# Will this change to a Trainium2 kernel pass its check?

The kernel runs 3 model parts in a row (unet, mamba780, pythia1b) on the 8 cores of one Trainium2 chip. It is written with Tile and Bass and kept as a source tree under src/, which a build step joins into one file. The check builds it, runs it in the instruction-level simulator with the race detector on, and compares the outputs with a reference. The source before the change passes.

## The change

~~~diff
--- a/src/mamba/rows.py
+++ b/src/mamba/rows.py
@@ -51,7 +51,6 @@
     (eng.copy if WHO[x] == "a" else eng.tensor_copy)(dst, bank[:]).then_inc(copied(k, x)[0], 1)
 def partial_send(k, j):
     k.pool.wait_ge(k.sem("mg.r24"), 64)
-    k.pool.wait_ge(k.sem("pa.ac"), 1)
     for x in range(3 * j, 3 * j + 3):
         k.pool.wait_ge(*copied(k, x))
     src = k.sb["pb"][:, j] if j < 2 else k.sb["pb2"][:]
--- a/src/schedule.py
+++ b/src/schedule.py
@@ -27,7 +27,7 @@
     after_gather(k, 0, k.act)
     stream.issue_by(k.act, k.sem("w.mo"), mamba.output_loads(k))
     prep.dmas(k)
-    warm(k, 22, k.ps[7])
+    warm(k, 27, k.ps[7])
     conv.convolve1(k)
     after_gather(k, 0, k.sp)
     stream.issue(k, unet.L_C2, unet.taps(k, 2, TAPS) + q[:1])
@@ -36,7 +36,7 @@
     stream.issue(k, unet.L_K, key[:1] + q[1:] + key[1:])
     stream.issue_by(k.act, k.sem("w.v"), unet.value(k))
     stream.issue_by(k.act, k.sem("w.o"), unet.out(k))
-    warm(k, 20, k.ps[0])
+    warm(k, 25, k.ps[0])
     conv.convolve2(k)
     after_sends(k, 1, k.pool)
     stream.issue_by(k.pool, k.sem("w.qkv"), pythia.attention(k, "q"))
@@ -49,7 +49,7 @@
     stream.issue_by(k.pool, k.sem("w.qkv"), pythia.attention(k, "v"))
     prep.columns(k, k.ps[7])
     prep.diagonals(k)
-    warm(k, 18, k.ps[5])
+    warm(k, 24, k.ps[5])
     attention.run(k, p_prep.dmas)
     conv.send(k, 3, "gB")
     prep.gains(k)
@@ -148,7 +148,7 @@
 def pythia_layer(k):
     b = k.ps
     k.sp.wait_ge(k.sem("mo.xp"), 1)
-    k.sp.wait_ge(k.sem("mo.l"), 64)
+    k.sp.wait_ge(k.sem("mg.r24"), 64)
     stream.issue(k, pythia.L_PO, pythia.out(k) + pythia.down(k, 1))
     m_output.sum24(k, b[6])
     rows.partial_pe(k, 5, b[1], (k.sem("mg.t"), 3))
@@ -174,6 +174,7 @@
     k.pe.wait_ge(*rows.copied(k, 5))
     p_attention.scores(k, b[3], b[1])
     p_attention.softmax(k, b[1])
+    k.pool.wait_ge(*stream.loaded(k, pythia.L_DN1))
     for j in range(3):
         rows.partial_send(k, j)
     ffn.up(k, b[0], range(0, 4))
~~~

## Review

The diff drops the wait on pa.ac in partial_send, swaps mo.l for mg.r24 on the sp engine, adds a pool wait on L_DN1 and lengthens three warm calls. Who increments and who waits for pa.ac, mg.r24 and mo.l, and where are pb, pb2 and partial_send used?

~~~text
$ grep -rnE 'pa\.ac|mg\.r24|mo\.l"|"pb2?"|partial_send|L_DN1|L_PO\b' src
src/mamba/output.py:36:    here, sent = k.sem("mg.r24"), k.sem("mo.l")
src/mamba/output.py:45:    pe.wait_ge(k.sem("mg.r24"), 64)
src/mamba/output.py:51:    v.wait_ge(k.sem("mg.r24"), 64)
src/mamba/rows.py:49:    dst = (k.sb["pb"][:, j] if j < 2 else k.sb["pb2"][:])[:, 512 * n : 512 * n + 512]
src/mamba/rows.py:52:def partial_send(k, j):
src/mamba/rows.py:53:    k.pool.wait_ge(k.sem("mg.r24"), 64)
src/mamba/rows.py:54:    k.pool.wait_ge(k.sem("pa.ac"), 1)
src/mamba/rows.py:57:    src = k.sb["pb"][:, j] if j < 2 else k.sb["pb2"][:]
src/mamba/plan.py:11:PLAN += pack("UG", 0, [("rx", (ROWS, 3, CH), BF), ("r24", (96, 2, CH), BF), ("link", (P, 384), BF), ("put2", (P, 2, 128), BF), ("pb", (P, 2, CH), BF),
src/mamba/plan.py:30:PLAN += pack("UG", 12288, [("pb2", (P, CH), BF)])
src/pythia/output.py:6:from src.pythia.plan import L_DN0, L_DN1, L_PO
src/pythia/output.py:16:    pe.wait_ge(ring(k, L_PO), TURN * (L_PO // RING + 1))
src/pythia/output.py:21:    for load in (L_DN0, L_DN1):
src/pythia/plan.py:20:L_VP, L_UP0, L_UP1, L_DN0, L_PO, L_DN1 = range(MAMBA_LOADS, MAMBA_LOADS + 6)
src/pythia/attention.py:27:    a.activation(s["pe1"][:, 0 : PAST + 1], bank[0:TOK, 0 : PAST + 1], ACT.Exp, bias=mx[:, 0:1], accum_out=mx[:, 1:2]).then_inc(k.sem("pa.ac"), 1)
src/pythia/attention.py:28:    v.wait_ge(k.sem("pa.ac"), 1)
src/pythia/attention.py:36:    pe.wait_ge(k.sem("pa.ac"), 1)
src/schedule.py:151:    k.sp.wait_ge(k.sem("mo.l"), 64)
src/schedule.py:152:    stream.issue(k, pythia.L_PO, pythia.out(k) + pythia.down(k, 1))
src/schedule.py:178:        rows.partial_send(k, j)
src/schedule.py:225:        k.sp.wait_ge(*stream.loaded(k, pythia.L_DN1))
~~~

The grep placed mg.r24 waits at output.py:45,51 and rows.py:53, one pa.ac increment at attention.py:27, and both mg.r24 and mo.l named at output.py:36. Which engine and transfers increment each of those two semaphores, and what do they read and write?

~~~text
$ cat -n src/mamba/output.py | sed -n '1,75p'
1	from src.common.exchange import to_all
2	from src.common.kernel import ALU, AXIS, BF
3	from src.common.roots import by_act
4	from src.common.turn import columns, turn
5	from src.mamba.config import EPS, INNER, LAST
6	def residual_rows(k, bank_a, bank_b):
7	    s, a = k.sb, k.act
8	    wide, fold, x = bank_a[:].bitcast(BF), bank_b[:].bitcast(BF), s["xrow"]
9	    rows = columns(wide[0:LAST], 8) + columns(fold[0:LAST], 2)
10	    turn(k, [(dst, s["yT"][:, ch, 384 - LAST : 384]) for ch, dst in enumerate(rows)]).then_inc(k.sem("mo.xp"), 1)
11	    by = x[:, 0:1280].rearrange("p (r q) -> p r q", q=160)
12	    a.wait_ge(k.sem("mo.xp"), 1)
13	    a.copy(by[:, :, 0:128], wide[0:LAST, 0:1024].rearrange("p (r q) -> p r q", q=128))
14	    for h in range(2):
15	        a.copy(by[:, :, 128 + h : 160 : 2], fold[0:LAST, 128 * h : 128 * h + 128].rearrange("p (r c) -> p r c", r=8)).then_inc(k.sem("mo.x"), 1)
16	    a.wait_ge(k.sem("mo.x"), 2)
17	    a.copy(x[:, 1280:1536], x[:, 0:256]).then_inc(k.sem("mo.x"), 1)
18	def residual_turn(k, bank):
19	    s, pe, a, x = k.sb, k.pe, k.act, k.sb["xrow"]
20	    turned = bank[:].bitcast(BF)[:, 0 : 12 * LAST]
21	    pe.wait_ge(k.sem("mo.x"), 3)
22	    turn(k, zip(columns(turned, 12, LAST), columns(x[:], 12))).then_inc(k.sem("mo.xp"), 1)
23	    a.wait_ge(k.sem("mo.xp"), 2)
24	    a.copy(s["xres"][:].rearrange("p c t -> p (c t)"), turned).then_inc(k.sem("mo.x"), 1)
25	def partial24(k, bank):
26	    s, pe, a, p = k.sb, k.pe, k.act, k.pool
27	    pe.wait_ge(k.sem("w.mo"), 16 * 3)
28	    pe.wait_ge(k.sem("mg.t"), 1)
29	    for m in range(3):
30	        for n in range(3):
31	            mm = pe.matmul(bank[32 * n : 32 * n + 32, :], s["gT24"][:, m], s["wor"][:, m, 512 * n : 512 * n + 512], start=(m == 0), stop=(m == 2),
32	                           tile_position=(0, 32 * n))
33	    mm.then_inc(k.sem("mo.pe24"), 1)
34	    a.wait_ge(k.sem("mo.pe24"), 1)
35	    a.copy(s["p24"][:], bank[0:96, :]).then_inc(k.sem("mo.p24"), 1)
36	    here, sent = k.sem("mg.r24"), k.sem("mo.l")
37	    p.wait_ge(k.sem("mg.sq"), 1)
38	    to_all(k, s["ssg24"][:].unsqueeze(2), s["ssq"][128 - LAST : 128, 2:3], "R p i -> S p R i", here, sent)
39	    p.wait_ge(k.sem("mo.p24"), 1)
40	    for n in range(3):
41	        to_all(k, s["r24"][:, :, 512 * n : 512 * n + 512], s["p24"][32 * n : 32 * n + LAST, :], "R (h a) c -> S (R a) h c", here, sent, h=2)
42	def sum24(k, bank):
43	    s, pe, v, dv = k.sb, k.pe, k.dve, k.sem("mo.dv24")
44	    bank_s = bank[:, 12 * LAST : 13 * LAST]
45	    pe.wait_ge(k.sem("mg.r24"), 64)
46	    for ch in range(12):
47	        for h in range(2):
48	            mm = pe.matmul(bank[:, LAST * ch : LAST * ch + LAST], s["r24"][:, h, 128 * ch : 128 * ch + 128], s["pick"][0:96, 32 + 24 * h : 56 + 24 * h],
49	                           start=(h == 0), stop=(h == 1))
50	    mm.then_inc(k.sem("mo.pe24"), 1)
51	    v.wait_ge(k.sem("mg.r24"), 64)
52	    v.tensor_reduce(s["rs24"][:], s["ssg24"][:], AXIS.X, ALU.add).then_inc(dv, 1)
53	    v.wait_ge(dv, 1)
54	    v.tensor_scalar(s["dgs"][:], s["eye"][0:LAST, 0:LAST], s["rs24"][:], None, ALU.mult).then_inc(dv, 1)
55	    pe.wait_ge(dv, 2)
56	    pe.matmul(bank_s, s["ones_f"][0:LAST, :], s["dgs"][:]).then_inc(k.sem("mo.pe24"), 1)
57	    v.wait_ge(k.sem("mo.pe24"), 3)
58	    v.tensor_scalar(s["rsb"][:], bank_s, 1.0 / INNER, EPS, ALU.mult, ALU.add).then_inc(dv, 1)
59	    by_act(k, s["rsb"][:], dv, 3, k.sem("mo.rs"), 1)
60	    v.wait_ge(dv, 4)
61	    y = bank[:, 0 : 12 * LAST].rearrange("p (c t) -> p c t", t=LAST)
62	    v.tensor_tensor(s["xf"][:], y, s["rsb"][:].unsqueeze(1).to_broadcast([128, 12, LAST]), ALU.mult).then_inc(dv, 1)
63	    v.wait_ge(dv, 5)
64	    v.wait_ge(k.sem("mo.x"), 4)
65	    v.tensor_tensor(s["xT"][:, 0:12], s["xf"][:], s["xres"][:], ALU.add).then_inc(dv, 1)
~~~

The same grep put the changed sp wait at schedule.py:151 and partial_send at schedule.py:178. What stands before and after these on each engine, from the gather to the later exchanges?

~~~text
$ cat -n src/schedule.py | sed -n '100,179p'
100	    for x in range(5):
101	        m_conv.activate(k, x)
102	    ssd.link(k, b[7])
103	    proj.gate(k, b[6], 1, "mg.z", 1)
104	    gate.copy_z(k, 1, b[6])
105	    ssd.turn(k)
106	    ssd.values(k)
107	    k.pe.wait_ge(k.sem("mf.ac"), 16)
108	    proj.gate(k, b[6], 0, "mg.z", 2)
109	    gate.copy_z(k, 0, b[6])
110	    gate.silu(k, 2)
111	    k.pe.wait_ge(k.sem("mf.ac"), 18)
112	    ssd.states(k, b[7], b[0])
113	    for c in (1, 0):
114	        gate.silu(k, c)
115	    ssd.inside(k, 2, b[4])
116	    rows.spread(k, 0, b[1])
117	    rows.spread(k, 1, b[2])
118	    ssd.carried(k, 2, b[7])
119	    gate.gate(k, 2, b[4])
120	    ssd.inside(k, 1, b[5])
121	    ssd.carried_pe(k, 1, b[0])
122	    ssd.inside(k, 0, b[3])
123	    rows.spread(k, 2, b[1], (k.sem("mr.rx"), 1))
124	    gate.turn(k, 2, b[6])
125	    ssd.carried_dve(k, 1, b[0])
126	    m_output.partial24(k, b[7])
127	    k.pe.wait_ge(k.sem("mg.t"), 2)
128	    k.pe.wait_ge(k.sem("ms.dv"), 13)
129	    m_output.residual_rows(k, b[4], b[6])
130	    gate.gate(k, 1, b[5])
131	    rows.partial_pe(k, 0, b[7], (k.sem("mo.p24"), 1))
132	    rows.partial_pe(k, 1, b[5], (k.sem("mg.dv"), 2))
133	    p_prep.gains(k)
134	    rows.copy(k, 0, b[7])
135	    rows.copy(k, 1, b[5])
136	    m_output.residual_turn(k, b[0])
137	    gate.turn(k, 1, b[1])
138	    gate.gate(k, 0, b[3])
139	    rows.partial_pe(k, 2, b[4], (k.sem("mo.x"), 3))
140	    gate.turn(k, 0, b[2])
141	    rows.copy(k, 2, b[4])
142	    rows.squares_send(k)
143	    rows.partial_pe(k, 3, b[0], (k.sem("mo.x"), 4))
144	    rows.copy(k, 3, b[0])
145	    load_table(k, SQRT)
146	    rows.partial_pe(k, 4, b[3], (k.sem("mg.out"), 3))
147	    rows.copy(k, 4, b[3])
148	def pythia_layer(k):
149	    b = k.ps
150	    k.sp.wait_ge(k.sem("mo.xp"), 1)
151	    k.sp.wait_ge(k.sem("mo.l"), 64)
152	    stream.issue(k, pythia.L_PO, pythia.out(k) + pythia.down(k, 1))
153	    m_output.sum24(k, b[6])
154	    rows.partial_pe(k, 5, b[1], (k.sem("mg.t"), 3))
155	    rows.copy(k, 5, b[1])
156	    p_norm.mean(k, b[6][:, 312:336])
157	    rows.partial_pe(k, 6, b[2], (k.sem("mg.t"), 4))
158	    rows.copy(k, 6, b[2])
159	    rows.squares_scale(k)
160	    p_norm.variance(k, b[6][:, 336:360])
161	    load_table(k, EXP)
162	    rows.partial_pe(k, 7, b[7], rows.copied(k, 0))
163	    rows.partial_pe(k, 8, b[5], rows.copied(k, 1))
164	    p_norm.affine(k, 0, "ha")
165	    p_norm.affine(k, 1, "hm")
166	    p_output.begin(k)
167	    k.pe.wait_ge(*rows.copied(k, 2))
168	    for i, out in enumerate((b[4][:, 0:48], b[4][:, 48:96], b[6][:, 0:48])):
169	        p_qkv.project(k, i, out)
170	    rows.copy(k, 7, b[7])
171	    rows.copy(k, 8, b[5])
172	    k.pe.wait_ge(*rows.copied(k, 3))
173	    p_qkv.finish(k, b[4][:, 0:96], b[6][:, 0:48], b[0])
174	    k.pe.wait_ge(*rows.copied(k, 5))
175	    p_attention.scores(k, b[3], b[1])
176	    p_attention.softmax(k, b[1])
177	    for j in range(3):
178	        rows.partial_send(k, j)
179	    ffn.up(k, b[0], range(0, 4))
~~~

In output.py:36-41 mg.r24 is passed as the arrival semaphore and mo.l as the local one, for sends whose sources are p24 and ssq; schedule.py:149-152 gates the ring loads L_PO and down 1. Where do p24, ssq, pb, pb2 and r24 lie in the plan of memory?

~~~text
$ cat -n src/mamba/plan.py | sed -n '1,60p'
1	from concourse import bass
2	from src.common.arena import pack
3	from src.common.kernel import BF, F32, P
4	from src.mamba.config import BC, CH, CHUNKS, EXTRA, HEADS, LAST, MINE, ROWS, U, WIDTH
5	from src.unet.plan import LOADS as UNET_LOADS
6	KC = CHUNKS + EXTRA
7	PLAN = pack("CONST", 4096, [("tri", (P, 128), F32), ("ones_f", (P, 128), F32), ("mask4", (P, 512), BF), ("mask_f", (P, 512), F32)])
8	PLAN += pack("MW", 0, [("wub", (P, KC, WIDTH), BF), ("wz", (P, KC, MINE), BF), ("wdt", (P, KC, HEADS), BF)])
9	PLAN += pack("CONST", 1632, [("tri_bf", (P, 128), BF), ("dah", (P, 18), BF), ("dal", (P, 18), BF), ("gT24", (P, 3, 32), BF)])
10	PLAN += pack("MO", 0, [("wor", (P, 3, CH), BF)])
11	PLAN += pack("UG", 0, [("rx", (ROWS, 3, CH), BF), ("r24", (96, 2, CH), BF), ("link", (P, 384), BF), ("put2", (P, 2, 128), BF), ("pb", (P, 2, CH), BF),
12	                       ("ssg24", (LAST, 8), F32), ("ssr", (96, 8, 3), F32)])
13	PLAN += pack("UG", 9216, [("yb", (P, 3, 512), BF)])
14	PLAN += pack("UG", 15360, [("p24", (96, 512), BF)])
15	PLAN += pack("MA", 7680, [("rb", (P, 3, CH), BF)])
16	PLAN += pack("UA", 6400, [
17	    ("E", (P, 18, 128), BF), ("vald", (P, 3, MINE), BF), ("vald2", (P, 2, MINE), BF), ("S1", (P, MINE), BF), ("S2", (P, MINE), BF),
18	    ("ysum", (P, 2, MINE), F32)])
19	PLAN += pack("UA", 19456, [("wcol", (P, 10), BF), ("pick", (P, 80), BF)])
20	PLAN += pack("UA", 2560, [("xrow", (LAST, CH), BF), ("xres", (P, 12, LAST), BF)])
21	PLAN += pack("MA", 0, [("sq", (P, CHUNKS, 384), BF)])
22	PLAN += pack("MA", 0, [("sz", (P, 3, MINE), BF), ("mg", (P, 3, MINE), BF), ("gT", (P, 3, 384), BF), ("sqj", (P, MINE), BF)])
23	PLAN += pack("MA", 7680, [("Rb", (P, 384), F32), ("uS", (P, 5, 392), BF), ("valT", (P, 3, 384), BF), ("putT", (P, 384), BF), ("getT", (P, 384), BF)])
24	PLAN += pack("MA", 16992, [
25	    ("dg", (P, 20, 128), BF), ("dskip", (P, 3, 128), BF), ("mvrow", (17, 128), BF), ("trow", (4, 640), BF), ("brow3", (1, 18), BF),
26	    ("gcol", (P, 17), F32), ("tapc", (P, 20), F32), ("b18", (P, 18), F32), ("skc", (P, 3), F32), ("rst", (P, 3), F32),
27	    ("dx", (P, 18), F32), ("dl", (P, 18), F32), ("dt", (P, 18), F32), ("da", (P, 18), F32), ("na", (P, 6), F32), ("nrl", (P, 18), F32),
28	    ("tot", (P, 18), F32), ("er", (P, 18), F32), ("de", (P, 18), F32), ("et", (P, 18), F32), ("ssq", (P, 3), F32),
29	    ("rs", (96, 3), F32), ("rs24", (24, 1), F32), ("pickx", (P, 80), F32)])
30	PLAN += pack("UG", 12288, [("pb2", (P, CH), BF)])
31	PLAN += pack("MA", 16992, [("rxs", (96, 3, 512), BF)])
32	FIRST = UNET_LOADS
33	L_U, L_UX, L_BC, L_BCX, L_Z, L_ZX, L_KP = range(FIRST, FIRST + 7)
34	LOADS = FIRST + 7
35	def _rows(dst, src):
36	    by = src.rearrange("(r q) n -> r q n", q=160)
37	    return [(dst[:, 0:8], src.rearrange("(r q) n -> q r n", q=160)[0:128])] + [(dst[:, 8 + h], by[:, 128 + h : 160 : 2]) for h in range(2)]
38	def _extra(dst, src):
39	    last = src[1408:1440].rearrange("(c h) n -> c h n", h=2)
40	    return [(dst[:, 10], src[1280:1408]), (dst[0:96, 11], src[1440:1536]), (dst[0:16, 12:14], last)]
41	def loads(k):
42	    wub, w = k.sb["wub"], {x: k.ins[f"mamba780_w_{x}"] for x in "zu"}
43	    mine = w["u"][:, bass.ds(k.rank(k.sp) * MINE, MINE)]
44	    out = []
45	    for dst, src in ((wub[:, :, U:BC], mine), (wub[:, :, BC:WIDTH], w["u"][:, 3072:3328]), (k.sb["wz"], w["z"])):
46	        out += [_rows(dst, src[0:1280]), _extra(dst, src)]
47	    return out
48	def dt_loads(k):
49	    dst, src = k.sb["wdt"], k.ins["mamba780_w_dt"]
50	    return _rows(dst, src[0:1280]) + _extra(dst, src)
51	def output_loads(k):
52	    by = k.ins["mamba780_w_o"].rearrange("(m p) n -> p m n", p=128)
53	    return [(k.sb["wor"][:, m], by[:, m]) for m in range(3)]
54	def vectors(k):
55	    s, ins = k.sb, {x: k.ins[f"mamba780_{x}"] for x in ("g_a", "taps", "dt_bias", "a_log", "skip", "g_o")}
56	    g, r = ins["g_a"], s["mvrow"]
57	    by = g[0:1280].rearrange("(r q) -> r q", q=160)
58	    out = [(r[0:8, :], by[:, 0:128], False)]
59	    out += [(r[8 + h : 9 + h, :].rearrange("o (r c) -> o r c", r=8), by[:, 128 + h : 160 : 2].unsqueeze(0), True) for h in range(2)]
60	    out += [(r[10:11, :], g[1280:1408].unsqueeze(0), False), (r[11:12, 0:96], g[1440:1536].unsqueeze(0), False)]
~~~

plan.py:11 and plan.py:30 place pb and pb2 in a region UG, and pythia/plan.py:20 numbers the loads. Which tiles of the pythia part lie in which region, and where do the loads L_PO and L_DN1 land?

~~~text
$ cat -n src/pythia/plan.py | sed -n '1,60p'
1	from src.common.arena import pack
2	from src.common.kernel import BF, F32, P
3	from src.mamba.plan import L_KP, LOADS as MAMBA_LOADS
4	from src.pythia.config import CHUNKS, HEAD, NROWS, OWN, TOK, UP
5	PLAN = pack("PK", 0, [("kT", (P, 2, TOK, 128), BF), ("pwq", (P, CHUNKS, HEAD), BF), ("pwk", (P, CHUNKS, HEAD), BF), ("pwv", (P, CHUNKS, HEAD), BF),
6	                      ("vp", (P, TOK, HEAD), BF)])
7	PLAN += pack("MA", 0, [("kp", (P, TOK, HEAD), BF)])
8	PLAN += pack("UW", 0, [("wup", (P, CHUNKS, 128 * UP), BF)])
9	PLAN += [("wdown", (P, UP, 2048), BF, "MW", 0), ("pwo", (P, 2, 2048), BF, "MW", 32768)]
10	PLAN += pack("SPARE", 3584, [("prow", (NROWS, 128), BF), ("pcol", (P, NROWS), F32), ("rot", (64, 64), BF)])
11	PLAN += pack("UA", 1280, [("y2row", (TOK, 2048), BF)])
12	PLAN += pack("UA", 6400, [
13	    ("xT", (P, CHUNKS, TOK), BF), ("ha", (P, CHUNKS, TOK), BF), ("hm", (P, CHUNKS, TOK), BF), ("pgain", (P, 4, CHUNKS, TOK), BF), ("pt1", (P, CHUNKS, TOK), BF),
14	    ("xf", (P, OWN, TOK), F32), ("xsq", (P, OWN, TOK), BF), ("xh", (P, OWN, TOK), BF), ("rsb", (P, TOK), F32), ("lnm", (P, TOK), F32), ("lnr", (P, TOK), F32),
15	    ("dgs", (TOK, TOK), F32), ("qk", (P, 2, 2, TOK), BF), ("vT", (P, 2, TOK), F32), ("prod", (P, 2, TOK), F32), ("sS", (P, TOK), F32),
16	    ("pe1", (TOK, 130), BF), ("pT", (P, TOK), BF), ("dg2", (TOK, 2, TOK), F32), ("rp", (P, 2, TOK), F32), ("mixT", (P, 2, TOK), BF),
17	    ("upb", (P, UP, TOK), F32), ("hid", (P, UP, TOK), BF), ("eye8", (P, 128), BF)])
18	PLAN += pack("MA", 0, [("rv", (P, 8, 2 * TOK), F32), ("po", (P, CHUNKS, TOK), F32), ("ysl", (P, 2, TOK), F32),
19	                          ("y2s", (TOK, HEAD), BF), ("smx", (TOK, 4), F32)])
20	L_VP, L_UP0, L_UP1, L_DN0, L_PO, L_DN1 = range(MAMBA_LOADS, MAMBA_LOADS + 6)
21	def _thirds(dst, src, cuts):
22	    return [(dst[:, a:b], src[:, a:b]) for a, b in zip(cuts, cuts[1:])]
23	def _rows(x):
24	    return x.rearrange("(k p) n -> p k n", p=128)
25	def early(k):
26	    past = k.ins["pythia1b_k_past"].rearrange("b o s e -> s (b o) e")
27	    return [_thirds(k.sb["kp"], past, (0, 8, 16, 24))]
28	def attention(k, names):
29	    return [(k.sb[f"pw{x}"][:], _rows(k.ins[f"pythia1b_w_{x}"])) for x in names]
30	def values(k):
31	    return [_thirds(k.sb["vp"], k.ins["pythia1b_v_past"].rearrange("b o s e -> s (b o) e"), (0, 8, 16, 24))]
32	def up(k, half):
33	    cuts = (0, 3, 6, 8) if half == 0 else (8, 11, 14, 16)
34	    return [_thirds(k.sb["wup"], _rows(k.ins["pythia1b_w_up"]), cuts)]
35	def down(k, half):
36	    cuts = (0, 2, 3, 4) if half == 0 else (4, 6, 7, 8)
37	    return [_thirds(k.sb["wdown"], _rows(k.ins["pythia1b_w_down"]), cuts)]
38	def out(k):
39	    o, w = _rows(k.ins["pythia1b_w_o"]), k.sb["pwo"]
40	    return [[(w[:, 0], o[:, 0]), (w[:, 1, 0:1024], o[:, 1, 0:1024]), (w[:, 1, 1024:2048], o[:, 1, 1024:2048])]]
~~~

output.py:38-41 calls to_all with two semaphores, and the diff waits on stream.loaded from the pool. How are to_all, loaded, issue, ring, pack and the region bases defined, and what do RING and TURN hold?

~~~text
$ grep -rnE 'def (to_all|loaded|issue|issue_by|ring|pack|warm|after_sends|after_gather)\b|RING\b|TURN\b|"ring|"UG"|"p24"|"ssq"' src
src/mamba/output.py:35:    a.copy(s["p24"][:], bank[0:96, :]).then_inc(k.sem("mo.p24"), 1)
src/mamba/output.py:38:    to_all(k, s["ssg24"][:].unsqueeze(2), s["ssq"][128 - LAST : 128, 2:3], "R p i -> S p R i", here, sent)
src/mamba/output.py:41:        to_all(k, s["r24"][:, :, 512 * n : 512 * n + 512], s["p24"][32 * n : 32 * n + LAST, :], "R (h a) c -> S (R a) h c", here, sent, h=2)
src/mamba/rows.py:28:        deal(k, k.sb["ssr"][32 * n : 32 * n + ROWS], k.sb["ssq"][:], "R (S a) i -> S a R i", k.sem("mr.s"), k.sem("mg.l"))
src/mamba/gate.py:25:    a.activation(s["sqj"][:], s["mg"][:, c], ACT.Square, accum_out=s["ssq"][:, c : c + 1]).then_inc(k.sem("mg.sq"), 1)
src/mamba/plan.py:11:PLAN += pack("UG", 0, [("rx", (ROWS, 3, CH), BF), ("r24", (96, 2, CH), BF), ("link", (P, 384), BF), ("put2", (P, 2, 128), BF), ("pb", (P, 2, CH), BF),
src/mamba/plan.py:13:PLAN += pack("UG", 9216, [("yb", (P, 3, 512), BF)])
src/mamba/plan.py:14:PLAN += pack("UG", 15360, [("p24", (96, 512), BF)])
src/mamba/plan.py:28:    ("tot", (P, 18), F32), ("er", (P, 18), F32), ("de", (P, 18), F32), ("et", (P, 18), F32), ("ssq", (P, 3), F32),
src/mamba/plan.py:30:PLAN += pack("UG", 12288, [("pb2", (P, CH), BF)])
src/mamba/prep.py:3:from src.common.stream import RING, TURN, ring
src/mamba/prep.py:60:        v.wait_ge(ring(k, i), TURN * (i // RING + 1))
src/pythia/output.py:3:from src.common.stream import RING, TURN, ring
src/pythia/output.py:16:    pe.wait_ge(ring(k, L_PO), TURN * (L_PO // RING + 1))
src/pythia/output.py:22:        pe.wait_ge(ring(k, load), TURN * (load // RING + 1))
src/pythia/attention.py:2:from src.common.stream import RING, TURN, ring
src/pythia/attention.py:50:    pe.wait_ge(ring(k, L_VP), TURN * (L_VP // RING + 1))
src/pythia/ffn.py:2:from src.common.stream import RING, TURN, ring
src/pythia/ffn.py:9:        pe.wait_ge(ring(k, load), TURN * (load // RING + 1))
src/pythia/prep.py:2:from src.common.stream import RING, TURN, ring
src/pythia/prep.py:32:    pe.wait_ge(ring(k, L_KP), TURN * (L_KP // RING + 1))
src/schedule.py:11:def after_sends(k, n, *engs):
src/schedule.py:14:def after_gather(k, n, *engs):
src/common/warm.py:1:def warm(k, n, bank):
src/common/arena.py:10:def pack(region, byte, tensors):
src/common/stream.py:1:RING = 8
src/common/stream.py:2:TURN = 48
src/common/stream.py:3:def ring(k, i):
src/common/stream.py:4:    return k.sem(f"w{i % RING}")
src/common/stream.py:5:def loaded(k, i):
src/common/stream.py:6:    return ring(k, i), TURN * (i // RING + 1)
src/common/stream.py:7:def issue(k, first, loads):
src/common/stream.py:10:        if i >= RING:
src/common/stream.py:11:            k.sp.wait_ge(ring(k, i), TURN * (i // RING))
src/common/stream.py:14:def issue_by(eng, sem, parts):
src/common/exchange.py:4:def to_all(k, dst, src, pattern, arrived, local, **sizes):
src/unet/plan.py:16:    ("gA", (P, CHUNKS, POS), BF, "UG", 0),
src/unet/plan.py:17:    ("gB", (P, CHUNKS, POS), BF, "UG", 10240),
src/unet/plan.py:53:    ("pt", (P, 2, 4, 512), BF, "UG", 0),
src/unet/attention.py:5:RING = ((6, 7), (0, 1))
(42 lines in all)
~~~

The plans put wdown at MW 0 and pwo at MW 32768, p24 at UG 15360, ssq in MA, and the grep put pack at arena.py:10. Where does each region begin and end, so does MW, the target of the loads behind the changed wait, reach a source of the sends?

~~~text
$ cat -n src/common/arena.py | sed -n '1,60p'
1	from contextlib import contextmanager
2	from src.common.kernel import BF, F32, P
3	BASE, END = 16640, 229344
4	SIZES = dict(CONST=8192, UW=33280, UG=23040, UA=19968, MO=9216, PK=49152, MA=27648, MW=29696, YT=7680, SPARE=4832)
5	START, _at = {}, BASE
6	for _name, _size in SIZES.items():
7	    START[_name] = _at
8	    _at += _size
9	assert _at <= END and not any(x % 256 for x in START.values()), START
10	def pack(region, byte, tensors):
11	    rows = []
12	    for name, shape, dtype in tensors:
13	        size = 2 if dtype == BF else 4
14	        for n in shape[1:]:
15	            size *= n
16	        rows.append((name, shape, dtype, region, byte))
17	        byte += (size + 31) // 32 * 32
18	    assert byte <= SIZES[region], (region, name, byte)
19	    return rows
20	def place(k, plan):
21	    for name, shape, dtype, region, byte in plan:
22	        k.sb[name] = k.nc.alloc_sbuf_tensor_at(name, list(shape), dtype, offset=START[region] + byte)
23	def banks(k):
24	    for i in range(8):
25	        k.ps[i] = k.nc.alloc_psum_tensor(f"bank{i}", [P, 512], F32)
26	@contextmanager
27	def section(k, name, ready=(), engines=("pe", "act", "dve", "pool", "sp")):
28	    k.sb.touched, k.ps.touched, done = frozenset(), frozenset(), {}
29	    with k.tc.tile_critical(name=name, done=done):
30	        yield
31	        tiles = [t[:] for t in (*(k.sb[n] for n in sorted(k.sb.touched)), *(k.ps[i] for i in sorted(k.ps.touched)))]
32	        for e in engines:
33	            fin = k.sem(f"{name}.{e}")
34	            getattr(k, e).nop().then_inc(fin, 1)
35	            done[(fin, 1)] = tiles
36	        for sem, tensors in ready:
37	            done[(k.sem(sem), 1)] = [t[:] for t in tensors]
~~~

The diff lets the pool wait for load L_DN1 before partial_send, and schedule.py:225 names that load again. Which sp instructions stand after schedule.py:152, and does another wait on mo.l or the sends follow?

~~~text
$ cat -n src/schedule.py | sed -n '179,245p'
179	    ffn.up(k, b[0], range(0, 4))
180	    k.pe.wait_ge(k.sem("pq.dv"), 3)
181	    p_attention.turn(k, b[3], b[4])
182	    p_attention.mix(k, b[6])
183	    ffn.up(k, b[0], range(4, 8))
184	    load_table(k, GELU)
185	    ffn.gelu(k, b[0])
186	    p_output.partial(k, b[1])
187	    p_output.send(k, b[1])
188	    on_rank0_wait(k, "un.rows", GAIN, "y0.ok")
189	def last_rows(k, y1):
190	    b = k.ps
191	    rows.finish(k, 0, b[2], rows.copied(k, 8))
192	    rows.send(k, y1[0], 0)
193	    rows.finish(k, 1, b[5])
194	    rows.send(k, y1[1], 1)
195	    rows.finish(k, 2, b[7])
196	    p_output.reduce_dve(k)
197	    rows.send(k, y1[2], 2)
198	    p_output.rows(k, b[0])
199	    for j in range(3):
200	        k.pool.wait_ge(k.sem(f"mo.own{j}"), 48)
201	        on_rank0_wait(k, f"mo.rows{j}", GAIN, f"y1.{j}")
202	    k.pool.wait_ge(k.sem("po.y"), 16)
203	    for n in range(5):
204	        k.pool.wait_ge(k.sem(f"agl{n}"), PIECES)
205	    k.pool.wait_ge(k.sem("mg.l"), 16 * 6)
206	    k.pool.wait_ge(k.sem("mr.l"), 16 * 3)
207	    sends_done(k, 4)
208	def store(k, out, dram):
209	    with k.tc.If(k.rank(k.sp) == 0):
210	        k.nc.sync.dma_start(out=out, in_=dram)
211	def run(k):
212	    arena.place(k, unet.PLAN)
213	    arena.place(k, mamba.PLAN)
214	    arena.place(k, pythia.PLAN)
215	    arena.banks(k)
216	    y0 = k.nc.dram_tensor("y0_rows", [512, 1280], BF)
217	    y1 = [k.nc.dram_tensor(f"y1_rows{j}", [128, 1536], BF) for j in range(3)]
218	    with arena.section(k, "unet"):
219	        unet_layer(k)
220	    with arena.section(k, "mamba", [("y0.ok", [y0]), *((f"y1.{j}", [y1[j]]) for j in range(3))]):
221	        mamba_stream(k, y0)
222	        mamba_layer(k, y0)
223	        pythia_layer(k)
224	        last_rows(k, y1)
225	        k.sp.wait_ge(*stream.loaded(k, pythia.L_DN1))
226	    with k.tc.manual_schedule(engines={mybir.EngineType.SP}):
227	        for half in (slice(0, 640), slice(640, 1280)):
228	            store(k, k.outs[0][:, half], y0[:, half])
229	        for j, i in enumerate(rows.BLOCKS):
230	            store(k, k.outs[1][128 * i : 128 * i + 128], y1[j][:, :])
231	        k.nc.sync.dma_start(out=k.outs[2], in_=k.sb["y2row"][:])
~~~

The warm calls at schedule.py:30,39,52 grow and after_sends is defined at schedule.py:11. What banks do the instructions around them use, what is issued on sp, and which semaphores do after_sends and after_gather wait for?

~~~text
$ cat -n src/schedule.py | sed -n '8,87p'
8	from src.pythia import attention as p_attention, ffn, norm as p_norm, output as p_output, plan as pythia, prep as p_prep, qkv as p_qkv
9	from src.unet import attention, conv, load, output, plan as unet
10	from src.unet.config import TAPS
11	def after_sends(k, n, *engs):
12	    for eng in engs:
13	        eng.wait_ge(k.sem(f"agl{n}"), PIECES)
14	def after_gather(k, n, *engs):
15	    for eng in engs:
16	        eng.wait_ge(arrival(k, n, "B"), 16 * (n // 2 + 1))
17	def unet_layer(k):
18	    load.dmas(k)
19	    stream.issue(k, unet.L_C1, unet.taps(k, 1, TAPS[:2]))
20	    q, key = unet.query_key(k, "q"), unet.query_key(k, "k")
21	    load.turn(k)
22	    prep.columns_begin(k)
23	    rows.squares_begin(k)
24	    prep.masks(k)
25	    conv.block1(k)
26	    load.late_dmas(k)
27	    after_gather(k, 0, k.act)
28	    stream.issue_by(k.act, k.sem("w.mo"), mamba.output_loads(k))
29	    prep.dmas(k)
30	    warm(k, 22, k.ps[7])
31	    conv.convolve1(k)
32	    after_gather(k, 0, k.sp)
33	    stream.issue(k, unet.L_C2, unet.taps(k, 2, TAPS) + q[:1])
34	    conv.block2(k)
35	    after_sends(k, 1, k.sp, k.act)
36	    stream.issue(k, unet.L_K, key[:1] + q[1:] + key[1:])
37	    stream.issue_by(k.act, k.sem("w.v"), unet.value(k))
38	    stream.issue_by(k.act, k.sem("w.o"), unet.out(k))
39	    warm(k, 20, k.ps[0])
40	    conv.convolve2(k)
41	    after_sends(k, 1, k.pool)
42	    stream.issue_by(k.pool, k.sem("w.qkv"), pythia.attention(k, "q"))
43	    conv.block3(k)
44	    after_gather(k, 2, k.sp)
45	    stream.issue(k, mamba.L_U, mamba.loads(k))
46	    stream.issue(k, pythia.L_KP, pythia.early(k))
47	    after_gather(k, 2, k.pool)
48	    stream.issue_by(k.pool, k.sem("w.dt"), mamba.dt_loads(k))
49	    stream.issue_by(k.pool, k.sem("w.qkv"), pythia.attention(k, "v"))
50	    prep.columns(k, k.ps[7])
51	    prep.diagonals(k)
52	    warm(k, 18, k.ps[5])
53	    attention.run(k, p_prep.dmas)
54	    conv.send(k, 3, "gB")
55	    prep.gains(k)
56	    k.pe.wait_ge(k.sem("un.h"), 8)
57	    warm(k, 14, k.ps[5])
58	    output.project(k)
59	    p_prep.columns(k, k.ps[5])
60	    p_prep.keys(k, (k.ps[0], k.ps[1]), k.ps[7])
61	def mamba_stream(k, y0):
62	    after_gather(k, 4, k.sp)
63	    stream.issue(k, pythia.L_VP, pythia.values(k) + pythia.up(k, 0) + pythia.up(k, 1))
64	    output.own_rows(k, y0)
65	    k.sp.wait_ge(k.sem("mj.pe"), 8)
66	    stream.issue(k, pythia.L_DN0, pythia.down(k, 0))
67	def mamba_layer(k, y0):
68	    b = k.ps
69	    k.pe.wait_ge(k.sem("pk.ac"), 6)
70	    output.turn_rows(k)
71	    norm.squares(k)
72	    proj.first(k, (b[3], b[1], b[2]))
73	    proj.dt(k, b[0])
74	    norm.sums(k, b[7])
75	    proj.channels(k, b[4], 128)
76	    decay.steps(k, b[0])
77	    proj.channels(k, b[5], 256)
78	    decay.cumulate(k, b[0])
79	    decay.fades(k, 0, b[7])
80	    norm.spread(k, b[6])
81	    m_conv.pad(k)
82	    decay.fades(k, 1, b[0])
83	    for x in (2, 0, 1, 3, 4):
84	        m_conv.scale(k, x)
85	    decay.fades(k, 2, b[7])
86	    m_conv.taps(k, 0)
87	    decay.fades(k, 3, b[0])
~~~

arena.py:4 gives MW 29696 bytes, so wdown and pwo run on into YT and SPARE and not UG; schedule.py:203-207 waits for other send counts but not mo.l. Hazards: tiles under the loads losing a wait, remote targets of partial_send losing pa.ac, pool and sp blocking, mo.l left unawaited. Which tiles do partial_send and its neighbours read and write?

~~~text
$ cat -n src/mamba/rows.py | sed -n '1,80p'
1	from src.common.exchange import deal, to_rank0
2	from src.common.kernel import ALU, AXIS
3	from src.common.roots import by_pool
4	from src.mamba.config import CH, EPS, INNER, ROWS
5	BLOCKS = (2, 1, 0)
6	WHO = "ddadaaaaa"
7	def residual(k):
8	    s, p = k.sb, k.pool
9	    p.wait_ge(k.sem("un.y"), 4)
10	    deal(k, s["rx"][:, :, 0:1280], s["xt"][:, 0:3], "R (S a) i c -> S a i (R c)", k.sem("mr.x"), k.sem("mg.l"))
11	def repeat(k):
12	    k.pool.wait_ge(k.sem("mr.x"), 16)
13	    k.pool.tensor_copy(k.sb["rx"][:, :, 1280:CH], k.sb["rx"][:, :, 0:256]).then_inc(k.sem("mr.dup"), 1)
14	def spread(k, j, bank, *waits):
15	    s, i = k.sb, BLOCKS[j]
16	    for wait in ((k.sem("mr.dup"), 1), *waits):
17	        k.pe.wait_ge(*wait)
18	    for n in range(3):
19	        mm = k.pe.matmul(bank[32 * n : 32 * n + 32, :], s["eye_bf"][0:ROWS, 0:32], s["rx"][:, i, 512 * n : 512 * n + 512], tile_position=(0, 32 * n))
20	    mm.then_inc(k.sem("mr.sp"), 1)
21	    k.act.wait_ge(k.sem("mr.sp"), j + 1)
22	    k.act.copy(s["rxs"][:, i], bank[0:96, :]).then_inc(k.sem("mr.rx"), 1)
23	def squares_begin(k):
24	    k.pool.memset(k.sb["ssr"][:], 1.0)
25	def squares_send(k):
26	    k.pool.wait_ge(k.sem("mg.sq"), 3)
27	    for n in range(3):
28	        deal(k, k.sb["ssr"][32 * n : 32 * n + ROWS], k.sb["ssq"][:], "R (S a) i -> S a R i", k.sem("mr.s"), k.sem("mg.l"))
29	def squares_scale(k):
30	    v, dv, rs = k.dve, k.sem("mr.dv"), k.sb["rs"][:]
31	    v.wait_ge(k.sem("mr.s"), 48)
32	    v.tensor_reduce(rs, k.sb["ssr"][:].rearrange("p r i -> p i r"), AXIS.X, ALU.add).then_inc(dv, 1)
33	    v.wait_ge(dv, 1)
34	    v.tensor_scalar(rs, rs, 1.0 / INNER, EPS, ALU.mult, ALU.add).then_inc(dv, 1)
35	    k.pool.wait_ge(dv, 2)
36	    by_pool(k, rs).then_inc(k.sem("mr.pool"), 1)
37	def copied(k, x):
38	    return k.sem(f"mr.e{WHO[x]}"), WHO[: x + 1].count(WHO[x])
39	def partial_pe(k, x, bank, *waits):
40	    s, pe, i, n = k.sb, k.pe, BLOCKS[x // 3], x % 3
41	    for wait in ((k.sem("mg.t"), 2 + x // 3), *waits):
42	        pe.wait_ge(*wait)
43	    for m in range(3):
44	        mm = pe.matmul(bank[:], s["gT"][:, m, 128 * i : 128 * i + 128], s["wor"][:, m, 512 * n : 512 * n + 512], start=(m == 0), stop=(m == 2))
45	    mm.then_inc(k.sem("mr.pe"), 1)
46	def copy(k, x, bank):
47	    j, n = x // 3, x % 3
48	    eng = {"a": k.act, "d": k.dve}[WHO[x]]
49	    dst = (k.sb["pb"][:, j] if j < 2 else k.sb["pb2"][:])[:, 512 * n : 512 * n + 512]
50	    eng.wait_ge(k.sem("mr.pe"), x + 1)
51	    (eng.copy if WHO[x] == "a" else eng.tensor_copy)(dst, bank[:]).then_inc(copied(k, x)[0], 1)
52	def partial_send(k, j):
53	    k.pool.wait_ge(k.sem("mg.r24"), 64)
54	    k.pool.wait_ge(k.sem("pa.ac"), 1)
55	    for x in range(3 * j, 3 * j + 3):
56	        k.pool.wait_ge(*copied(k, x))
57	    src = k.sb["pb"][:, j] if j < 2 else k.sb["pb2"][:]
58	    deal(k, k.sb["rb"][:, BLOCKS[j]], src, "R (S a) c -> S (R a) c", k.sem(f"mr.r{j}"), k.sem("mr.l"))
59	def finish(k, j, bank, *waits):
60	    s, pe, v, i = k.sb, k.pe, k.dve, BLOCKS[j]
61	    for wait in ((k.sem(f"mr.r{j}"), 16), *waits):
62	        pe.wait_ge(*wait)
63	    for n in range(3):
64	        mm = pe.matmul(bank[32 * n : 32 * n + 32, :], s["pick"][:, 0:32], s["rb"][:, i, 512 * n : 512 * n + 512], tile_position=(0, 32 * n))
65	    mm.then_inc(k.sem("mr.fin"), 1)
66	    for wait in ((k.sem("mr.fin"), j + 1), (k.sem("mr.pool"), 1), (k.sem("mr.rx"), 3)):
67	        v.wait_ge(*wait)
68	    v.scalar_tensor_tensor(s["yb"][0:96, i], bank[0:96, :], s["rs"][:, i : i + 1], s["rxs"][:, i], ALU.mult, ALU.add).then_inc(k.sem("mr.y"), 1)
69	def send(k, dram, j):
70	    out = dram.rearrange("(s a) c -> s a c", s=8)
71	    def moves(r):
72	        return [(out[r, :, 512 * n : 512 * n + 512], k.sb["yb"][32 * n : 32 * n + ROWS, BLOCKS[j]]) for n in range(3)]
73	    k.pool.wait_ge(k.sem("mr.y"), j + 1)
74	    k.act.wait_ge(k.sem("mr.y"), j + 1)
75	    for dst, src in moves(0):
76	        k.act.dma_start(out=dst, in_=src).then_inc(k.sem(f"mo.own{j}"), 16)
77	    to_rank0(k, moves, f"mo.rows{j}")
~~~

With pa.ac dropped from partial_send and mo.l dropped at schedule.py:151, the semantics of the sends decide. In the exchange module that the earlier grep named for to_all, how do the arrived and local semaphores rise, for which cores, and what does sends_done wait for?

~~~text
$ grep -rnE . src/common/exchange.py
1:from concourse.replica_groups import get_cc_xor_peer_info
2:from src.common.kernel import CORES
3:PIECES = 64
4:def to_all(k, dst, src, pattern, arrived, local, **sizes):
5:    return k.pool.remote_dma_broadcast_einops(dst, src, remote_sem=arrived, local_sem=local, repeat=pattern, sizes=sizes or None)
6:def deal(k, dst, src, pattern, arrived, local):
7:    return k.pool.remote_dma_broadcast_einops(dst, src, remote_sem=arrived, local_sem=local, rearrange=pattern)
8:def arrival(k, n, piece):
9:    return k.sem(f"ag{n % 2}{piece}")
10:def gather160(k, n, buf, wide, fold, cut, sem, value):
11:    width = wide.shape[1]
12:    js = width // 128
13:    local = k.sem(f"agl{n}")
14:    def straight(piece, a, b):
15:        to_all(k, buf[:, 0:8, a:b], wide[:, a:b], "R p t -> S p R t", arrival(k, n, piece), local)
16:    k.pool.wait_ge(sem, value - 1)
17:    straight("A", 0, cut)
18:    k.pool.wait_ge(sem, value)
19:    for h in range(2):
20:        to_all(k, buf[:, 8 + h, 0:width], fold[h : 32 * js : 2, :], "R (j c) t -> S (R c) (j t)", arrival(k, n, "F"), local, j=js)
21:    straight("B", cut, width)
22:def engines(rank):
23:    mask = get_cc_xor_peer_info(rank, rank).peer_dma_mask
24:    return [e for e in range(16) if mask >> e & 1]
25:GAIN = sum(len(engines(r)) for r in range(1, CORES))
26:def to_rank0(k, moves, sem):
27:    for arm in k.pool.switch_core_id(n=128):
28:        r = arm.logical % CORES
29:        if r == 0:
30:            k.pool.nop()
31:            continue
32:        peer = get_cc_xor_peer_info(arm.logical, r)
33:        assert peer.peer_dma_mask == sum(1 << e for e in engines(r))
34:        todo = moves(r)
35:        for i, (dst, src) in enumerate(todo):
36:            mask = sum(1 << e for e in engines(r)[i :: len(todo)])
37:            k.pool.remote_dma(dst, src, k.sem(sem), k.sem("p2p"), peer.peer_pid, peer.peer_routing_id, mask)
38:def on_rank0_wait(k, sem, value, ready):
39:    for arm in k.pool.switch_core_id(n=128):
40:        if arm.logical % CORES == 0:
(51 lines in all)
~~~

exchange.py shows every send raising its remote and local semaphores; after the change nothing printed waits for mo.l, though schedule.py:203-207 awaits the other local counts. How do the libraries treat a local count that no engine has waited for when a kernel or section ends: a clear, a race or nothing?

~~~text
$ grep -rnE 'local_sem.*(wait|race|order|end|must)|(must|never|un)[ -]?(be )?(wait|await)[a-z]*.*sem|sem(aphore)?s?.*(clear|reset|reuse|recycl).*(end|exit|race|order|kernel|finish)|(clear|reset).*sem.*(race|end|exit|pending)|in[- ]flight' docs
(library or docs, not printed)
~~~

The docs grep did not show the checker's rule for an unawaited local count. According to 02-tile.md:319, a send with local_sem= may still be unfinished behind a Sync dependency or a tc.strict_bb_all_engine_barrier(). Does the run report the increments of mo.l as unordered with that clear?

## Verdict

1. The change removes pa.ac from partial_send, replaces mo.l by mg.r24 at schedule.py:151, adds a pool wait for L_DN1 and lengthens warm.
2. pa.ac rises at pythia/attention.py:27. pb and pb2 stay guarded by rows.py:55-56, and the mg.r24 wait at rows.py:53 stays for the peers. Whether each peer's last use of MA under rb precedes its p24 send was not read to the end.
3. The loads fill wdown and pwo from MW 0 and 32768. MW holds 29696 bytes, so they reach YT and SPARE. p24 lies at UG 15360 to 16384; pb starts at 9216+6144+768+512=16640 and pb2 ends at 12288+3072=15360. Neither overwrites p24. Other readers of YT and SPARE were not all read.
4. The pool waits for L_DN1, issued by sp at schedule.py:152 after mo.xp and mg.r24. The sends behind mg.r24 stand ahead of partial_send in the traced order, so a cycle is unlikely. The bodies of warm and of stream.issue remain unread.
5. The weightiest risk is mo.l. output.py:36-41 raises it by four sends, and the grep showed its one wait at schedule.py:151. schedule.py:203-207 awaits agl, mg.l, mr.l and sends_done, and arena.py:32-35 adds engine nops. Arrival on mg.r24 does not say that the local increments have landed. A clear at the end is then likely unordered with them: a semaphore race. The checker's rule was not read and stays open.

Forecast: semaphore race.

## The check

~~~text
tile_stack_unet_mamba780_pythia1b.py: 39 modules, 1863 lines
E   concourse.bass_interp.WorkerRaceCondition: Worker process crashed during simulation: 1 (exit code 1), 2 (exit code 1), 3 (exit code 1), 4 (exit code 1), 5 (exit code 1), 6 (exit code 1), 7 (exit code 1), 8 (exit code 1)
E   Worker 1 raised bass_rust.SemaphoreRace: Pool (I-6575) clears semaphore 200:mo_l from 64 to 0 but is not ordered after these increments of it, which may then land after it:
E     Pool (I-2490) (incremented it to 16)
E     Pool (I-2492) (incremented it to 32)
E     Pool (I-2493) (incremented it to 48)
E     Pool (I-2494) (incremented it to 64)
E   (The other workers' errors are in this exception's `raised`, and on stderr.)
1 failed
~~~

## Finding the cause

The run answered the open question: worker 1 reports that Pool (I-6575) clears mo_l without an order after the four increments up to 64. The patch puts the lost wait beside the other waits for local counts at schedule.py:205-206. Does the check then pass, or does it name another fault?

The message names semaphore 200:mo_l: Pool (I-6575) clears it from 64 to 0 while its increments to 16, 32, 48 and 64 (I-2490, I-2492, I-2493, I-2494) are not ordered before the clear. They belong to the four to_all sends at output.py:38-41, which pass mo.l as local semaphore. The grep over src showed one wait for it, k.sp.wait_ge(k.sem("mo.l"), 64) at schedule.py:151, and the change replaced that wait by one on mg.r24. The arrival count does not order the local increments. At schedule.py:203-207 the pool awaits agl, mg.l, mr.l and sends_done, with mo.l missing, so nothing now holds the clear back until the local increments have landed.

~~~diff
--- a/src/schedule.py
+++ b/src/schedule.py
@@ -203,6 +203,7 @@
     k.pool.wait_ge(k.sem("po.y"), 16)
     for n in range(5):
         k.pool.wait_ge(k.sem(f"agl{n}"), PIECES)
+    k.pool.wait_ge(k.sem("mo.l"), 64)
     k.pool.wait_ge(k.sem("mg.l"), 16 * 6)
     k.pool.wait_ge(k.sem("mr.l"), 16 * 3)
     sends_done(k, 4)
~~~

The race on mo_l disappears, because the pool waits for 64 before the section ends and before the clear. The earlier sp wait on mg.r24 stays as the change set it. The check likely passes, although the lines on YT, SPARE and the peers' MA were not all read.

~~~text
tile_stack_unet_mamba780_pythia1b.py: 39 modules, 1864 lines
Relative error of output 0 in the simulator: 2.766e-03
Relative error of output 1 in the simulator: 4.697e-03
Relative error of output 2 in the simulator: 5.477e-03
1 passed
~~~

## Why

The four to_all sends at src/mamba/output.py:38-41 pass mg.r24 as remote semaphore and mo.l as local semaphore. The change replaced the one wait on mo.l, on sp at src/schedule.py:151, by a wait on mg.r24. The waits of the pool at src/schedule.py:203-206 name agl, mg.l and mr.l, but not mo.l. The first run ended in a SemaphoreRace: Pool clears mo_l from 64 to 0 without being ordered after four increments of it. The patch added only k.pool.wait_ge(k.sem("mo.l"), 64) before the mg.l wait, kept the rest of the change, and the check passed.

In these runs, the clear of mo_l raced where mg.r24 was awaited but mo.l was not, and the versions that passed had a wait for mo.l at 64, on sp before the change and on the pool after the patch.

Read before the verdict: src/mamba/output.py:1-75, src/schedule.py:100-179, src/mamba/plan.py:1-60, src/pythia/plan.py:1-60, src/common/arena.py:1-60, src/schedule.py:179-245, src/schedule.py:8-87, src/mamba/rows.py:1-80.
